# Will this change to a Trainium2 kernel pass its check?

The kernel runs 3 model parts in a row (persimmon, moonl, qwen317) on the 8 cores of one Trainium2 chip. It is written with Tile and Bass and kept as a source tree under src/, which a build step joins into one file. The check builds it, runs it in the instruction-level simulator with the race detector on, and compares the outputs with a reference. The source before the change passes.

## The change

~~~diff
--- a/src/persimmon/norm_in.py
+++ b/src/persimmon/norm_in.py
@@ -8,20 +8,21 @@
     job.touch(m.norm_cols16, m.norm_cols)
     hold(job.dve, *job.norm_cols_marks)
     job.norm_cols_ready = job.V.tick(job.dve.tensor_copy(m.norm_cols[:], m.norm_cols16[:]))
-def norm_tile(job, t, on_act=False):
-    m, dve = job.mem, job.dve
-    x = m.x[:, t, :]
-    if on_act:
-        job.touch(m.room4, m.norm_junk)
-        less, scale, ready = layer_stats_on_act(job, x, WIDTH, EPS, m.room4, m.norm_junk[:], [job.x_marks[t], job.room4_read])
-        hold(dve, ready)
-        job.room4_read = normed = job.V.tick(dve.tensor_scalar(x, x, less, scale, Op.add, Op.mult))
-        return normed
+def norm_tile(job, t):
+    m, dve, x = job.mem, job.dve, job.mem.x[:, t, :]
     job.touch(m.room)
     hold(dve, job.x_marks[t])
     mean, scale, ready = layer_stats(job, [x[:, 512 * i : 512 * i + 512] for i in range(4)], EPS, m.room)
     hold(dve, ready)
     return job.V.tick(dve.tensor_scalar(x, x, mean, scale, Op.subtract, Op.mult))
+def stats_on_act(job, t):
+    m = job.mem
+    job.touch(m.room4, m.norm_junk)
+    return layer_stats_on_act(job, m.x[:, t, :], WIDTH, EPS, m.room4, m.norm_junk[:], [job.x_marks[t]])
+def apply_stats(job, t, less, scale, ready):
+    x = job.mem.x[:, t, :]
+    hold(job.dve, ready)
+    return job.V.tick(job.dve.tensor_scalar(x, x, less, scale, Op.add, Op.mult))
 def flip_tiles(job, tiles, normed, banks, every):
     m, pe, width = job.mem, job.pe, 128 * len(tiles)
     per_bank, marks = 1024 // width, []
--- a/src/persimmon/opening.py
+++ b/src/persimmon/opening.py
@@ -4,8 +4,6 @@
 from src.persimmon.qkv import project, project_one
 from src.persimmon.rotate import Rotation, spread_rows
 from src.persimmon.rotate import tables as turn_tables
-SOON = (0, 1, 2)
-LATE = (3, 4, 5)
 class Opening:
     def __init__(self, job, vectors):
         m = self.mem = job.mem
@@ -21,11 +19,10 @@
         self.own = [plan.load_own_rows(job, half, ()) for half in range(2)]
         self.flip_banks, job.v_marks, job.qkT_marks = m.ring(6, 7), [None] * 6, [None] * 6
         self.rotation, self.sets, self.full, self.normed, self.flipped = Rotation(job), {}, {}, {}, {}
-        job.room4_read = None
     def banks(self, t):
         return self.mem.banks[t % 3], self.mem.banks[3 + t % 3]
-    def norm(self, t, on_act=False):
-        self.normed[t] = norm_in.norm_tile(self.job, t, on_act)
+    def norm(self, t):
+        self.normed[t] = norm_in.norm_tile(self.job, t)
     def turn_over(self, tiles, every):
         marks = norm_in.flip_tiles(self.job, tiles, [self.normed[t] for t in tiles], self.flip_banks, every)
         self.flipped.update(dict.fromkeys(tiles, marks))
@@ -43,33 +40,42 @@
         job, m = self.job, self.mem
         self.norm(0)
         norm_in.columns(job)
-        for t in (0, 1):
-            self.turn_over((t,), 2)
-            self.one(t, 0)
-            self.one(t, 1)
-            self.norm(t + 1)
+        self.turn_over((0,), 2)
+        self.one(0, 0)
+        spread_rows(job, self.rows.landed(), (m.banks[2], m.banks[5]))
+        turn_tables(job)
+        self.one(0, 1)
+        self.norm(1)
+        self.turn_over((1,), 2)
+        self.one(1, 0)
+        self.one(1, 1)
+        self.norm(2)
         self.one(0, 2)
         self.one(1, 2)
-        spread_rows(job, self.rows.landed(), (m.banks[2], m.banks[5]))
-        turn_tables(job)
         self.begin(0)
         self.turn_over((2,), 2)
         for which in range(3):
             self.one(2, which)
         self.norm(3)
         self.begin(1)
+        stats = norm_in.stats_on_act(job, 4)
+        self.norm(5)
         self.finish(0)
-        self.norm(5)
-        self.norm(4, on_act=True)
+        self.turn_over((3,), 2)
+        self.all(3)
         self.begin(2)
         self.finish(1)
-        self.turn_over(LATE, 4)
-        for t in LATE:
-            self.all(t)
-            self.flip(t - 3)
-            self.finish(t - 1)
-            if t < 5:
-                self.begin(t)
+        self.normed[4] = norm_in.apply_stats(job, 4, *stats)
+        self.turn_over((4, 5), 4)
+        self.flip(0)
+        self.all(4)
+        self.begin(3)
+        self.finish(2)
+        self.flip(1)
+        self.all(5)
+        self.begin(4)
+        self.finish(3)
+        self.flip(2)
         tables.vectors(job, self.vectors)
         self.flip(3)
         self.begin(5)
--- a/src/schedule.py
+++ b/src/schedule.py
@@ -32,7 +32,7 @@
     m_plan.load_projections(job, [projected])
     steps = p_attention.begin(job).tiles(range(6), sender(job))
     advance(steps, 3)
-    keep(job, m.banks[7], 14)
+    keep(job, m.banks[7], 4)
     opening.close(m.banks[7])
     return opening.own, steps
 def persimmon_attention_up(job):
@@ -101,8 +101,6 @@
         projection = m_project.Projection(job)
         with job.section():
             ready = m_enter.latent(job, 0, own, flipped, m.banks[6])
-            m_plan.load_down(job, [lowered])
-            q_plan.load_keys(job, [lowered])
             m_project.turn_tables(job, m.banks[4], [lowered])
             lat = m_enter.flip_latent(job, 0, ready, m.banks[7])
         x.gather(m.latent0[:], lat[:])
@@ -124,17 +122,18 @@
         with job.section():
             advance(steps, 2)
             projection.banks, projection.swap_banks = m.ring(0, 1, 7), m.ring(4)
-            job.result([m.tokens1], [projection.queries(1)])
+            asked = projection.queries(1)
+            job.result([m.tokens1], [asked])
             projection.arrange(1)
             full = projection.keys_values(1)
-            q_plan.load_weights(job, [full])
-            q_plan.load_small(job, [full])
-    return attention, steps
+            m_plan.load_down(job, [lowered, asked])
+            q_plan.load_keys(job, [lowered, asked])
+    return attention, steps, full
 def send_y0(job, buffer, half):
     rows = getattr(job.mem, f"rows{half}")
     job.exchange.to_first(lambda r: buffer[r], rows[:])
     job.sp.dma_start(buffer[0], rows[:])
-def moonl_attention(job, attention, steps):
+def moonl_attention(job, attention, steps, projected):
     m, x = job.mem, job.exchange
     received = numbered(m, "recv", range(5))
     narrow = lambda t: t[:, : m_config.WIDTH]
@@ -168,12 +167,14 @@
         job.act.preload_act_table_set("silu_and_others")
         for half in range(2):
             with job.section():
-                if half == 0:
-                    q_prepare.tables(job)
                 full = gate_up.blocks(half, range(m_config.HIDDEN_BLOCKS))
                 job.result([getattr(m, f"tokens{half}")], [full])
                 if half:
                     q_plan.load_values(job, [full])
+                    q_prepare.tables(job)
+                else:
+                    q_plan.load_weights(job, [projected])
+                    q_plan.load_small(job, [projected])
     return gate_up, y0
 def moonl_down(job, gate_up):
     m, x = job.mem, job.exchange
@@ -222,8 +223,7 @@
     q_plan.place(job.mem)
     with job.tc.manual_schedule():
         persimmon_attention_up(job)
-        attention, steps = persimmon_down_moonl_entry(job)
-        gate_up, y0 = moonl_attention(job, attention, steps)
+        gate_up, y0 = moonl_attention(job, *persimmon_down_moonl_entry(job))
         y1 = moonl_down(job, gate_up)
         with job.tc.If(job.rank < 1):
             for half in range(2):
~~~

## Review

Nothing has been printed besides the change itself. The change splits the on_act norm of tile 4, reorders the opening, and moves several loads in schedule.py. What do the first lines of src/schedule.py import, and what do they set as sections, results and waits?

~~~text
$ cat -n src/schedule.py | sed -n '1,80p'
1	from src.common.arena import BF16
2	from src.common.attend import advance, finish
3	from src.common.warm import keep
4	from src.moonl import attention as m_attention
5	from src.moonl import config as m_config
6	from src.moonl import enter as m_enter
7	from src.moonl import middle as m_middle
8	from src.moonl import mlp as m_mlp
9	from src.moonl import plan as m_plan
10	from src.moonl import project as m_project
11	from src.moonl import tail as m_tail
12	from src.persimmon import attention as p_attention
13	from src.persimmon import middle as p_middle
14	from src.persimmon import mlp as p_mlp
15	from src.persimmon import opening as p_opening
16	from src.persimmon import plan as p_plan
17	from src.persimmon import tail as p_tail
18	from src.qwen317 import attend as q_attend
19	from src.qwen317 import enter as q_enter
20	from src.qwen317 import finish as q_finish
21	from src.qwen317 import plan as q_plan
22	from src.qwen317 import prepare as q_prepare
23	from src.qwen317 import project as q_project
24	def numbered(m, name, numbers):
25	    return [getattr(m, f"{name}{i}") for i in numbers]
26	def sender(job):
27	    return lambda tile: getattr(job.mem, f"send{tile % 3}")
28	def persimmon_opening(job):
29	    m = job.mem
30	    opening = p_opening.Opening(job, p_plan.VECTORS + m_plan.VECTORS + q_plan.VECTORS)
31	    projected = opening.projections()
32	    m_plan.load_projections(job, [projected])
33	    steps = p_attention.begin(job).tiles(range(6), sender(job))
34	    advance(steps, 3)
35	    keep(job, m.banks[7], 14)
36	    opening.close(m.banks[7])
37	    return opening.own, steps
38	def persimmon_attention_up(job):
39	    m, x = job.mem, job.exchange
40	    received = numbered(m, "recv", range(6))
41	    with job.section():
42	        own, steps = persimmon_opening(job)
43	    with x.block([*(r[:] for r in received), m.gathered0[:], m.gathered1[:]], sends=8):
44	        for t in range(6):
45	            if t == 4:
46	                with job.section():
47	                    advance(steps, 1)
48	                    p_middle.flip_half(job, 0, normed, (m.banks[0], m.banks[1]))
49	                x.gather(m.gathered0[:], m.flipped0[:])
50	            with job.section():
51	                if t == 3:
52	                    advance(steps, 3)
53	                    normed = p_middle.norm_rows(job, 0, own[0], m.ring(0, 1, 7))
54	                _, rows, copies = finish(steps)
55	                job.result([rows], copies)
56	            x.scatter(received[t][:], rows[:])
57	        assert next(steps, None) is None
58	        up = p_mlp.Up(job)
59	        with job.section():
60	            up.blocks(0, range(0, 1))
61	            normed = p_middle.norm_rows(job, 1, own[1], m.ring(6, 7))
62	            up.blocks(0, range(1, 4))
63	            p_middle.flip_half(job, 1, normed, (m.banks[4], m.banks[5]))
64	        x.gather(m.gathered1[:], m.flipped1[:])
65	        with job.section():
66	            up.blocks(0, range(4, 8))
67	        with job.section():
68	            raised = up.blocks(1, range(8))
69	            m_plan.load_gate_up(job, [raised])
70	            m_plan.load_attention(job, [raised])
71	            m_attention.silence_copy(job)
72	    job.up_ready = up.ready
73	def own_rows(job, half):
74	    return getattr(job.mem, f"rows{half}")[: m_config.rows(half), : m_config.WIDTH]
75	def enter_moonl(job, half):
76	    m = job.mem
77	    job.tail_marks[half] = p_tail.rows_out(job, half, m.ring(6, 7))[-1:]
78	    return m_enter.norm(job, half, own_rows(job, half), job.tail_marks[half], m.entry_normed)
79	def persimmon_down_moonl_entry(job):
80	    m, x = job.mem, job.exchange
~~~

The printed schedule lines do not show how the opening orders its engines. What does src/persimmon/opening.py do in one, all, flip, begin, finish and the run before the change?

~~~text
$ cat -n src/persimmon/opening.py | sed -n '1,80p'
1	from src.common import norms, tables
2	from src.common.stream import Batch
3	from src.persimmon import norm_in, plan
4	from src.persimmon.qkv import project, project_one
5	from src.persimmon.rotate import Rotation, spread_rows
6	from src.persimmon.rotate import tables as turn_tables
7	SOON = (0, 1, 2)
8	LATE = (3, 4, 5)
9	class Opening:
10	    def __init__(self, job, vectors):
11	        m = self.mem = job.mem
12	        self.job, self.vectors = job, vectors
13	        plan.load_inputs(job)
14	        tables.build(job)
15	        self.rows = Batch(job, job.act, "rows_landed")
16	        plan.load_rows(job, self.rows)
17	        job.act.preload_act_table_set("natural_log_exp_and_others")
18	        norms.constants(job)
19	        plan.load_weights(job)
20	        plan.load_bias_rows(job)
21	        self.own = [plan.load_own_rows(job, half, ()) for half in range(2)]
22	        self.flip_banks, job.v_marks, job.qkT_marks = m.ring(6, 7), [None] * 6, [None] * 6
23	        self.rotation, self.sets, self.full, self.normed, self.flipped = Rotation(job), {}, {}, {}, {}
24	        job.room4_read = None
25	    def banks(self, t):
26	        return self.mem.banks[t % 3], self.mem.banks[3 + t % 3]
27	    def norm(self, t, on_act=False):
28	        self.normed[t] = norm_in.norm_tile(self.job, t, on_act)
29	    def turn_over(self, tiles, every):
30	        marks = norm_in.flip_tiles(self.job, tiles, [self.normed[t] for t in tiles], self.flip_banks, every)
31	        self.flipped.update(dict.fromkeys(tiles, marks))
32	    def one(self, t, which):
33	        self.full[t] = project_one(self.job, t, which, self.flipped[t], self.banks(t)[which == 2])
34	    def all(self, t):
35	        self.full[t] = project(self.job, t, self.flipped[t], *self.banks(t))
36	    def begin(self, t):
37	        self.sets[t] = self.rotation.begin(t, self.full[t], *self.banks(t))
38	    def finish(self, t):
39	        self.rotation.finish(self.sets[t])
40	    def flip(self, t, bank=None):
41	        self.rotation.flip(t, self.sets[t], bank or self.flip_banks.next())
42	    def projections(self):
43	        job, m = self.job, self.mem
44	        self.norm(0)
45	        norm_in.columns(job)
46	        for t in (0, 1):
47	            self.turn_over((t,), 2)
48	            self.one(t, 0)
49	            self.one(t, 1)
50	            self.norm(t + 1)
51	        self.one(0, 2)
52	        self.one(1, 2)
53	        spread_rows(job, self.rows.landed(), (m.banks[2], m.banks[5]))
54	        turn_tables(job)
55	        self.begin(0)
56	        self.turn_over((2,), 2)
57	        for which in range(3):
58	            self.one(2, which)
59	        self.norm(3)
60	        self.begin(1)
61	        self.finish(0)
62	        self.norm(5)
63	        self.norm(4, on_act=True)
64	        self.begin(2)
65	        self.finish(1)
66	        self.turn_over(LATE, 4)
67	        for t in LATE:
68	            self.all(t)
69	            self.flip(t - 3)
70	            self.finish(t - 1)
71	            if t < 5:
72	                self.begin(t)
73	        tables.vectors(job, self.vectors)
74	        self.flip(3)
75	        self.begin(5)
76	        self.flip(4)
77	        return self.full[5]
78	    def close(self, bank):
79	        self.finish(5)
80	        self.flip(5, bank)
~~~

The printed lines showed the old opening order: tile t projects into bank t modulo 3 and bank 3 plus t modulo 3, flips alternate over banks 6 and 7. What does src/persimmon/rotate.py do in tables, spread_rows, begin and finish, and with which waits?

~~~text
$ cat -n src/persimmon/rotate.py | sed -n '1,80p'
1	from concourse import mybir
2	from src.common.norms import inverse_root
3	from src.common.order import Ring, hold
4	from src.persimmon.config import EPS, HEAD, SCALE, TILES, TURN
5	Op, Act = mybir.AluOpType, mybir.ActivationFunctionType
6	AX = mybir.AxisListType
7	PARTS = ((slice(0, TURN), slice(TURN, 2 * TURN), -1.0), (slice(TURN, 2 * TURN), slice(0, TURN), 1.0))
8	def spread_rows(job, landed, banks):
9	    m, pe = job.mem, job.pe
10	    job.touch(m.ones, m.small_rows, m.qkv_bias, m.head_gain, *(b.pair for b in banks))
11	    job.ones_ready = job.V.tick(job.dve.memset(m.ones[:], 1.0))
12	    hold(pe, job.ones_ready, landed)
13	    pe.matmul(banks[0].f32, m.ones[:1, :], m.small_rows[:, :512], start=True, stop=True)
14	    full = job.P.tick(pe.matmul(banks[1].f32[:, :384], m.ones[:1, :], m.small_rows[:, 512:], start=True, stop=True))
15	    hold(job.dve, full)
16	    banks[0].free = job.V.tick(job.dve.tensor_copy(m.qkv_bias[:, :512], banks[0].f32))
17	    hold(job.act, full)
18	    job.act.activation(m.qkv_bias[:, 512:], banks[1].f32[:, :256], Act.Copy)
19	    gains = m.head_gain[:].rearrange("p j e -> p (j e)")
20	    banks[1].free = job.A.tick(job.act.activation(gains, banks[1].f32[:, 256:384], Act.Copy))
21	    job.spread_marks = [banks[0].free, banks[1].free, landed]
22	def tables(job):
23	    m, pool, G = job.mem, job.pool, job.G
24	    job.touch(m.turn_a, m.turn_b, m.angles, m.head_gain)
25	    hold(pool, *job.spread_marks)
26	    cos, sin = m.angles[:, 0], m.angles[:, 1]
27	    for j, scale in ((0, SCALE), (1, 1.0)):
28	        every = lambda cut: m.head_gain[:, j, cut].unsqueeze(1).broadcast_to([128, TILES, cut.stop - cut.start])
29	        rest = slice(2 * TURN, HEAD)
30	        for to, other, sign in PARTS:
31	            pool.tensor_tensor(m.turn_a[:, :, j, to], cos, every(to), Op.mult)
32	            last = G.tick(pool.tensor_tensor(m.turn_b[:, :, j, to], sin, every(other), Op.mult))
33	            hold(pool, last)
34	            last = G.tick(pool.tensor_scalar(m.turn_b[:, :, j, to], m.turn_b[:, :, j, to], sign * scale, None, Op.mult))
35	        last = G.tick(pool.tensor_copy(m.turn_a[:, :, j, rest], every(rest)))
36	        if scale != 1.0:
37	            hold(pool, last)
38	            last = G.tick(pool.tensor_scalar(m.turn_a[:, :, j, :], m.turn_a[:, :, j, :], scale, None, Op.mult))
39	    job.turn_ready = last
40	class Scratch:
41	    def __init__(self, m, i):
42	        self.qk, self.turned, self.squares = (getattr(m, f"{n}{i}") for n in ("qk", "turned", "squares"))
43	        self.crossed, self.qkr, self.sums = (getattr(m, f"{n}{i}") for n in ("crossed", "qkr", "qk_sums"))
44	        self.tensors = (self.qk, self.turned, self.squares, self.crossed, self.qkr, self.sums)
45	        self.squared = self.reduced = self.summed = self.flipped = self.ready = None
46	class Rotation:
47	    def __init__(self, job):
48	        self.job, self.sets = job, Ring([Scratch(job.mem, i) for i in range(2)])
49	    def begin(self, t, full, qk_bank, v_bank):
50	        job, m, s = self.job, self.job.mem, self.sets.next()
51	        dve, act, pool = job.dve, job.act, job.pool
52	        job.touch(m.qkv_bias, m.v, m.turn_a, m.turn_b, qk_bank.pair, v_bank.pair, *s.tensors)
53	        hold(dve, full, s.squared, s.summed, *job.spread_marks)
54	        flat = s.qk[:].rearrange("p h e -> p (h e)")
55	        qk = qk_bank.free = job.V.tick(dve.tensor_tensor(flat, qk_bank.f32, m.qkv_bias[:, :512], Op.add))
56	        hold(act, qk, s.reduced)
57	        s.squared = job.A.tick(act.activation(s.squares[:], s.qk[:], Act.Square))
58	        v_bank.free = job.V.tick(dve.tensor_tensor(m.v[:, t, :], v_bank.f32[:, :256], m.qkv_bias[:, 512:], Op.add))
59	        job.v_marks[t] = v_bank.free
60	        four = lambda ap: ap.rearrange("p (j h) e -> p j h e", j=2)
61	        spread = lambda ap: ap.unsqueeze(2).broadcast_to([128, 2, 4, ap.shape[-1]])
62	        hold(pool, qk, job.turn_ready, s.ready)
63	        turned = job.G.tick(pool.tensor_tensor(four(s.turned[:]), four(s.qk[:]), spread(m.turn_a[:, t]), Op.mult))
64	        for to, other, _ in PARTS:
65	            crossed = four(s.crossed[:, :, to])
66	            last = job.G.tick(pool.tensor_tensor(crossed, four(s.qk[:, :, other]), spread(m.turn_b[:, t, :, to]), Op.mult))
67	        hold(pool, turned, last)
68	        both = s.turned[:, :, : 2 * TURN]
69	        s.summed = job.G.tick(pool.tensor_tensor(both, both, s.crossed[:], Op.add))
70	        return s
71	    def finish(self, s):
72	        job, dve = self.job, self.job.dve
73	        sums, scale = s.sums[:, :8], s.sums[:, 8:]
74	        hold(dve, s.squared)
75	        s.reduced = job.V.tick(dve.tensor_reduce(sums, s.squares[:], AX.X, Op.add))
76	        ready = inverse_root(job, scale, sums, 1.0 / HEAD, EPS, s.reduced)
77	        hold(dve, ready, s.summed, s.flipped)
78	        out = s.qkr[:].rearrange("p (h e) -> p h e", h=8)
79	        spread = scale.unsqueeze(2).broadcast_to([128, 8, HEAD])
80	        s.ready = job.V.tick(dve.tensor_tensor(out, s.turned[:], spread, Op.mult))
~~~

The opening lines did not show the norm code around the split. What do the whole lines of src/persimmon/norm_in.py show of room4, norm_junk, flip_tiles and their waits?

~~~text
$ cat -n src/persimmon/norm_in.py | sed -n '1,60p'
1	from concourse import mybir
2	from src.common.norms import layer_stats, layer_stats_on_act
3	from src.common.order import hold
4	from src.persimmon.config import BLOCKS, EPS, WIDTH
5	Op, Act = mybir.AluOpType, mybir.ActivationFunctionType
6	def columns(job):
7	    m = job.mem
8	    job.touch(m.norm_cols16, m.norm_cols)
9	    hold(job.dve, *job.norm_cols_marks)
10	    job.norm_cols_ready = job.V.tick(job.dve.tensor_copy(m.norm_cols[:], m.norm_cols16[:]))
11	def norm_tile(job, t, on_act=False):
12	    m, dve = job.mem, job.dve
13	    x = m.x[:, t, :]
14	    if on_act:
15	        job.touch(m.room4, m.norm_junk)
16	        less, scale, ready = layer_stats_on_act(job, x, WIDTH, EPS, m.room4, m.norm_junk[:], [job.x_marks[t], job.room4_read])
17	        hold(dve, ready)
18	        job.room4_read = normed = job.V.tick(dve.tensor_scalar(x, x, less, scale, Op.add, Op.mult))
19	        return normed
20	    job.touch(m.room)
21	    hold(dve, job.x_marks[t])
22	    mean, scale, ready = layer_stats(job, [x[:, 512 * i : 512 * i + 512] for i in range(4)], EPS, m.room)
23	    hold(dve, ready)
24	    return job.V.tick(dve.tensor_scalar(x, x, mean, scale, Op.subtract, Op.mult))
25	def flip_tiles(job, tiles, normed, banks, every):
26	    m, pe, width = job.mem, job.pe, 128 * len(tiles)
27	    per_bank, marks = 1024 // width, []
28	    job.touch(m.table16, m.norm_cols)
29	    hold(pe, job.tables_ready, *normed)
30	    for first in range(0, BLOCKS, per_bank):
31	        bank, ks = banks.next(), range(first, min(first + per_bank, BLOCKS))
32	        job.touch(bank.pair)
33	        hold(pe, bank.free)
34	        for k in ks:
35	            for j, t in enumerate(tiles):
36	                at = width * (k - first) + 128 * j
37	                src = m.x[:, t, :].rearrange("p (c k) -> p k c", k=BLOCKS)[:, k, :]
38	                last = pe.transpose(bank.b16[:, at : at + 128], src, job.ident)
39	        full = job.P.tick(last)
40	        on_dve = first // per_bank % every == every - 1
41	        hold(job.dve if on_dve else job.act, full, job.norm_cols_ready)
42	        for k in ks:
43	            out = m.hT[:, k, 128 * tiles[0] : 128 * tiles[0] + width]
44	            src = bank.b16[:, width * (k - first) : width * (k - first) + width]
45	            gain, bias = m.norm_cols[:, 0, k : k + 1], m.norm_cols[:, 1, k : k + 1]
46	            if on_dve:
47	                bank.free = job.V.tick(job.dve.tensor_scalar(out, src, gain, bias, Op.mult, Op.add))
48	            else:
49	                bank.free = job.A.tick(job.act.activation(out, src, Act.Identity, bias=bias, scale=gain))
50	            marks.append(bank.free)
51	    return marks
~~~

norm_in.py lines 14 to 19 showed the old tile 4 waits, and line 3 imports hold from src/common/order.py. What do hold, Mark and Clock there count and compare?

~~~text
$ cat -n src/common/order.py | sed -n '1,40p'
1	from typing import NamedTuple
2	class Mark(NamedTuple):
3	    sem: object
4	    n: int
5	class Clock:
6	    def __init__(self, tc, name):
7	        self.sem, self.n = tc.alloc_semaphore(name), 0
8	    def tick(self, inst):
9	        inst.then_inc(self.sem, 1)
10	        self.n += 1
11	        return Mark(self.sem, self.n)
12	def hold(engine, *marks):
13	    for m in marks:
14	        if m is not None:
15	            engine.wait_ge(m.sem, m.n)
16	class Ring:
17	    def __init__(self, items):
18	        self.items, self.k = list(items), 0
19	    def next(self):
20	        self.k += 1
21	        return self.items[(self.k - 1) % len(self.items)]
22	class Slot:
23	    def __init__(self, t):
24	        self.t, self.free = t, None
~~~

norm_in.py line 2 imports both layer statistics functions from src/common/norms.py. Which engines write room and room4 there, and with which waits?

~~~text
$ cat -n src/common/norms.py | sed -n '1,60p'
1	from concourse import mybir
2	from src.common.order import hold
3	Act = mybir.ActivationFunctionType
4	EPS = {1e-5: 0, 1e-6: 1}
5	def constants(job):
6	    job.touch(job.mem.eps)
7	    for eps, at in EPS.items():
8	        job.eps_ready = job.V.tick(job.dve.memset(job.mem.eps[:, at : at + 1], eps))
9	def inverse_root(job, out, src, scale, eps, ready):
10	    act, A = job.act, job.A
11	    job.touch(job.mem.eps)
12	    hold(act, ready, job.eps_ready)
13	    last = A.tick(act.activation(out, src, Act.Ln, bias=job.mem.eps[: out.shape[0], EPS[eps] : EPS[eps] + 1], scale=scale))
14	    hold(act, last)
15	    return A.tick(act.activation(out, out, Act.Exp, scale=-0.5))
16	def layer_stats(job, parts, eps, room):
17	    dve, V = job.dve, job.V
18	    for i, part in enumerate(parts):
19	        last = V.tick(dve.bn_stats(room[:, 6 * i : 6 * i + 6], part))
20	    hold(dve, last)
21	    last = V.tick(dve.bn_aggr(room[:, 24:26], room[:, : 6 * len(parts)]))
22	    return room[:, 24:25], room[:, 26:27], inverse_root(job, room[:, 26:27], room[:, 25:26], 1.0, eps, last)
23	def layer_stats_on_act(job, x, n, eps, room, junk, arrived):
24	    act, A = job.act, job.A
25	    hold(act, *arrived)
26	    last = A.tick(act.activation(junk, x, Act.Identity, accum_out=room[:, 0:1]))
27	    hold(act, last)
28	    last = A.tick(act.mul(room[:, 1:2], room[:, 0:1], -1.0 / n))
29	    hold(act, last)
30	    last = A.tick(act.activation(junk, x, Act.Square, bias=room[:, 1:2], accum_out=room[:, 2:3]))
31	    return room[:, 1:2], room[:, 3:4], inverse_root(job, room[:, 3:4], room[:, 2:3], 1.0 / n, eps, last)
~~~

schedule.py line 21 imports q_plan from src/qwen317/plan.py. Which offsets, phases and waits do load_keys, load_weights and load_small use there?

~~~text
$ cat -n src/qwen317/plan.py | sed -n '1,80p'
1	import numpy as np
2	from src.common.arena import BF16, F32
3	EIGHT = ("core_a", "core_b", "hbm")
4	SHARDS = {
5	    **{f"qwen317_w_{n}": (None, EIGHT) for n in "qkv"},
6	    **{f"qwen317_{n}_past": (None, EIGHT, None, None) for n in "kv"},
7	    "qwen317_w_o": (EIGHT, None),
8	}
9	VECTORS = ["qwen317_g_a"]
10	def place(mem):
11	    put = mem.place
12	    put("kcache", (128, 16, 512), BF16, 106496, (7, 11))
13	    put("wqkv3", (128, 16, 512), BF16, 57344, (8, 11))
14	    put("wo3", (128, 2, 2048), BF16, 49152, (8, 11))
15	    put("vcache", (128, 16, 4, 128), BF16, 73728, (10, 11))
16	    put("spread_q", (128, 16, 32), BF16, 98304, (9, 11))
17	    put("spread_p", (128, 4, 16, 32), BF16, 99328, (9, 11))
18	    put("gain3", (32, 2, 128), BF16, 206432, (8, 11))
19	    put("angles3", (32, 2, 64), BF16, 206944, (8, 11))
20	    put("turn3", (32, 2, 2, 128), F32, 207200, (8, 11))
21	    put("pick", (32, 2), F32, 209248, (8, 11))
22	    put("x3", (16, 2048), F32, 0, (11, 11))
23	    put("h3", (16, 2048), BF16, 8192, (11, 11))
24	    put("h3T", (128, 16, 32), BF16, 23424, (11, 11))
25	    put("qk3", (32, 2, 128), F32, 12800, (11, 11))
26	    put("v3", (32, 128), F32, 13824, (11, 11))
27	    put("turned3", (32, 2, 128), F32, 14336, (11, 11))
28	    put("crossed3", (32, 2, 128), F32, 15360, (11, 11))
29	    put("junk3", (32, 128), F32, 16384, (11, 11))
30	    put("qkr3", (32, 2, 128), BF16, 16896, (11, 11))
31	    put("stats3", (32, 16), F32, 17408, (11, 11))
32	    put("p3", (32, 512), BF16, 17472, (11, 11))
33	    put("mix3", (32, 128), F32, 18496, (11, 11))
34	    put("mixr3", (32, 128), BF16, 19008, (11, 11))
35	    put("mixT3", (128, 32), BF16, 19264, (11, 11))
36	    put("y3", (16, 2048), BF16, 19328, (11, 11))
37	def load_keys(job, after):
38	    m = job.mem
39	    job.touch(m.kcache)
40	    src = job.ins["qwen317_k_past"].rearrange("b o (p j) e -> p (b o) (j e)", j=4)
41	    job.kcache_marks = [job.stream.load(m.kcache[:, 4 * i : 4 * i + 4, :], src[:, 4 * i : 4 * i + 4], after) for i in range(4)]
42	def load_values(job, after):
43	    m = job.mem
44	    job.touch(m.vcache)
45	    src = job.ins["qwen317_v_past"].rearrange("b o (p j) e -> p (b o) j e", j=4)
46	    job.vcache_marks = [job.stream.load(m.vcache[:, 4 * i : 4 * i + 4], src[:, 4 * i : 4 * i + 4], after) for i in range(4)]
47	def load_weights(job, after):
48	    m, load = job.mem, job.stream.load
49	    job.touch(m.wqkv3, m.wo3)
50	    job.wqkv3_marks = []
51	    for n, at, width in (("q", 0, 256), ("k", 256, 128), ("v", 384, 128)):
52	        w = job.ins[f"qwen317_w_{n}"].rearrange("(k p) c -> p k c", p=128)
53	        job.wqkv3_marks.append(load(m.wqkv3[:, :, at : at + width], w, after))
54	    wo = job.ins["qwen317_w_o"].rearrange("(k p) c -> p k c", p=128)
55	    job.wo3_mark = load(m.wo3[:], wo, after)
56	def load_small(job, after):
57	    m, ins, load = job.mem, job.ins, job.stream.load
58	    job.touch(m.gain3, m.angles3, m.pick)
59	    job.small3_marks = []
60	    for j, n in enumerate(("g_qn", "g_kn")):
61	        g = ins[f"qwen317_{n}"].rearrange("(o c) -> o c", o=1).broadcast_to([32, 128])
62	        job.small3_marks.append(load(m.gain3[:, j, :], g, after))
63	    for j, n in enumerate(("cos", "sin")):
64	        job.small3_marks.append(load(m.angles3[:, j, :], ins[f"qwen317_{n}"].broadcast_to([32, 64]), after))
65	    pick = job.nc.inline_tensor((np.arange(32)[:, None] % 2 == np.arange(2)[None, :]).astype(np.float32), name="pick")
66	    job.small3_marks.append(load(m.pick[:], pick[:, :], after))
~~~

src/qwen317/plan.py lines 37 to 66 showed that load_keys, load_weights and load_small pass the marks in after on to job.stream.load. Hazards: finish(4) appears nowhere in the changed projections(), so flip(4) may use stale qkr; scratch and bank reuse; bank 7 under keep; late kcache and weight loads; q_prepare.tables. What does flip in src/persimmon/rotate.py read and hold?

~~~text
$ cat -n src/persimmon/rotate.py | sed -n '71,110p'
71	    def finish(self, s):
72	        job, dve = self.job, self.job.dve
73	        sums, scale = s.sums[:, :8], s.sums[:, 8:]
74	        hold(dve, s.squared)
75	        s.reduced = job.V.tick(dve.tensor_reduce(sums, s.squares[:], AX.X, Op.add))
76	        ready = inverse_root(job, scale, sums, 1.0 / HEAD, EPS, s.reduced)
77	        hold(dve, ready, s.summed, s.flipped)
78	        out = s.qkr[:].rearrange("p (h e) -> p h e", h=8)
79	        spread = scale.unsqueeze(2).broadcast_to([128, 8, HEAD])
80	        s.ready = job.V.tick(dve.tensor_tensor(out, s.turned[:], spread, Op.mult))
81	    def flip(self, t, s, bank):
82	        job, m, pe = self.job, self.job.mem, self.job.pe
83	        job.touch(m.qkT, m.table16, bank.pair, s.qkr)
84	        hold(pe, s.ready, bank.free)
85	        for j in range(4):
86	            last = pe.transpose(bank.b16[:, 128 * j : 128 * j + 128], s.qkr[:, 128 * j : 128 * j + 128], job.ident)
87	        s.flipped = job.P.tick(last)
88	        hold(job.act, s.flipped)
89	        src = bank.b16[:, :512].rearrange("p (j i) -> p j i", j=4)
90	        bank.free = job.A.tick(job.act.activation(m.qkT[:, :, 128 * t : 128 * t + 128], src, Act.Copy))
91	        job.qkT_marks[t] = bank.free
~~~

Lines 81 to 91 showed that flip waits for s.ready and copies s.qkr into qkT for tile t, and line 80 in finish is the writer of s.qkr there. Is finish of the rotation, or a write of qkr, called from any other line of src/ that would make up for the missing finish(4)?

~~~text
$ grep -rnE '\.finish\(|qkr\b|"qkr|s\.ready|\.sets\b|(qk|turned|squares|crossed|qkr|qk_sums)\{i\}' src
src/qwen317/plan.py:30:    put("qkr3", (32, 2, 128), BF16, 16896, (11, 11))
src/persimmon/opening.py:23:        self.rotation, self.sets, self.full, self.normed, self.flipped = Rotation(job), {}, {}, {}, {}
src/persimmon/opening.py:37:        self.sets[t] = self.rotation.begin(t, self.full[t], *self.banks(t))
src/persimmon/opening.py:39:        self.rotation.finish(self.sets[t])
src/persimmon/opening.py:41:        self.rotation.flip(t, self.sets[t], bank or self.flip_banks.next())
src/persimmon/opening.py:61:        self.finish(0)
src/persimmon/opening.py:65:        self.finish(1)
src/persimmon/opening.py:70:            self.finish(t - 1)
src/persimmon/opening.py:79:        self.finish(5)
src/persimmon/opening.py:82:        self.job.result([self.mem.x, self.mem.hT], [self.sets[5].flipped])
src/persimmon/plan.py:27:        put(f"qk{i}", (128, 8, 64), F32, 156672 + 2048 * i, (0, 0))
src/persimmon/plan.py:28:        put(f"turned{i}", (128, 8, 64), F32, 160768 + 2048 * i, (0, 0))
src/persimmon/plan.py:29:        put(f"squares{i}", (128, 8, 64), F32, 164864 + 2048 * i, (0, 0))
src/persimmon/plan.py:30:        put(f"crossed{i}", (128, 8, 32), F32, 168960 + 1024 * i, (0, 0))
src/persimmon/plan.py:31:        put(f"qkr{i}", (128, 512), BF16, 171008 + 1024 * i, (0, 0))
src/persimmon/plan.py:32:        put(f"qk_sums{i}", (128, 16), F32, 192256 + 64 * i, (0, 0))
src/persimmon/rotate.py:43:        self.crossed, self.qkr, self.sums = (getattr(m, f"{n}{i}") for n in ("crossed", "qkr", "qk_sums"))
src/persimmon/rotate.py:44:        self.tensors = (self.qk, self.turned, self.squares, self.crossed, self.qkr, self.sums)
src/persimmon/rotate.py:48:        self.job, self.sets = job, Ring([Scratch(job.mem, i) for i in range(2)])
src/persimmon/rotate.py:50:        job, m, s = self.job, self.job.mem, self.sets.next()
src/persimmon/rotate.py:62:        hold(pool, qk, job.turn_ready, s.ready)
src/persimmon/rotate.py:78:        out = s.qkr[:].rearrange("p (h e) -> p h e", h=8)
src/persimmon/rotate.py:80:        s.ready = job.V.tick(dve.tensor_tensor(out, s.turned[:], spread, Op.mult))
src/persimmon/rotate.py:83:        job.touch(m.qkT, m.table16, bank.pair, s.qkr)
src/persimmon/rotate.py:84:        hold(pe, s.ready, bank.free)
src/persimmon/rotate.py:86:            last = pe.transpose(bank.b16[:, 128 * j : 128 * j + 128], s.qkr[:, 128 * j : 128 * j + 128], job.ident)
~~~

The grep showed calls of self.finish only at opening.py lines 61, 65, 70 and 79, with line 39 passing them on to the rotation, and qkr written only at rotate.py lines 78 to 80, so the changed order has no finish(4). What does keep in src/common/warm.py write to bank 7, and does it wait for the last reader?

~~~text
$ cat -n src/common/warm.py | sed -n '1,20p'
1	from src.common.order import hold
2	def keep(job, bank, n):
3	    if n:
4	        job.touch(job.mem.table16, bank.pair)
5	        hold(job.pe, job.tables_ready, bank.free)
6	        for _ in range(n):
7	            job.pe.matmul(bank.f32, job.ident, job.mem.table16[:, :512], start=True, stop=True)
~~~

keep holds bank.free. The plan lines did not show who consumes the moved Qwen loads. What do the functions of src/qwen317/prepare.py hold, and which engines write turn3 and read kcache?

~~~text
$ cat -n src/qwen317/prepare.py | sed -n '1,65p'
1	from concourse import mybir
2	from src.common.order import hold
3	from src.qwen317.config import SCALE
4	Op = mybir.AluOpType
5	def flip_keys(job, sequences, banks):
6	    m, pe = job.mem, job.pe
7	    job.touch(m.kcache, m.table16)
8	    for pair in range(sequences.start // 2, sequences.stop // 2):
9	        bank = banks.next()
10	        job.touch(bank.pair)
11	        hold(pe, bank.free, job.kcache_marks[pair // 2])
12	        for i in range(8):
13	            src = m.kcache[:, 2 * pair + i // 4, 128 * (i % 4) : 128 * (i % 4) + 128]
14	            last = pe.transpose(bank.b16[:, 128 * i : 128 * i + 128], src, job.ident)
15	        full = job.P.tick(last)
16	        dst = m.kcache[:, 2 * pair : 2 * pair + 2, :].rearrange("p b k -> p (b k)")
17	        if pair % 2:
18	            hold(job.act, full)
19	            bank.free = job.A.tick(job.act.activation(dst, bank.b16, mybir.ActivationFunctionType.Copy))
20	        else:
21	            hold(job.dve, full)
22	            bank.free = job.V.tick(job.dve.tensor_copy(dst, bank.b16))
23	        job.key_marks[pair] = bank.free
24	def tables(job):
25	    m, pool, G = job.mem, job.pool, job.G
26	    job.touch(m.gain3, m.angles3, m.turn3)
27	    hold(pool, *job.small3_marks)
28	    for j, scale in ((0, SCALE), (1, 1.0)):
29	        for part, sign in ((0, -scale), (1, scale)):
30	            to, other = slice(64 * part, 64 * part + 64), slice(64 - 64 * part, 128 - 64 * part)
31	            a, b = m.turn3[:, 0, j, to], m.turn3[:, 1, j, to]
32	            pool.tensor_tensor(a, m.gain3[:, j, to], m.angles3[:, 0, :], Op.mult)
33	            last = G.tick(pool.tensor_tensor(b, m.gain3[:, j, other], m.angles3[:, 1, :], Op.mult))
34	            hold(pool, last)
35	            pool.tensor_scalar(a, a, scale, None, Op.mult)
36	            job.turn3_ready = G.tick(pool.tensor_scalar(b, b, sign, None, Op.mult))
37	def clear(job, after):
38	    m, pool = job.mem, job.pool
39	    job.touch(m.spread_q, m.spread_p)
40	    hold(pool, *after)
41	    pool.memset(m.spread_q[:], 0.0)
42	    job.cleared = job.G.tick(pool.memset(m.spread_p[:], 0.0))
~~~

flip_keys holds kcache_marks and tables holds small3_marks. The dropped finish(4) decides the forecast. Does the check report a mismatch in the outputs, or does another hazard stop the run first?

## Verdict

1. The change reorders the opening, splits the norm of tile 4, and moves loads and q_prepare.tables.
2. The old loop (opening.py 67 to 72) called finish(t - 1), so t = 5 gave finish(4) before flip(4) at line 76. The new body lists finish(0) to finish(3); close has finish(5) at line 79. finish(4) is lost, and the grep found no other call.
3. Rotation has two scratch sets (rotate.py 48), so tiles 0, 2 and 4 share one. flip(4) holds s.ready (line 84), still the mark of finish(2), and transposes qkr written by finish(2) into the qkT columns of tile 4. The mark is met and the bytes are written: no deadlock, race or unwritten read. Tile 4 gets the queries and keys of tile 2.
4. Banks: begin(t - 3) comes before each reuse, and flip(0) and flip(1) precede finish(2) and finish(3). Bank 7: keep holds bank.free (warm.py 5).
5. room4 and norm_junk serve one tile; apply_stats holds ready, and flip_tiles holds normed[4].
6. Loads: kcache waits for lowered and asked; flip_keys holds kcache_marks, and tables holds small3_marks. wqkv3 and wo3 hold the keys_values mark as before.
7. The engine of gather and Tile's order across sections were not read, so those stay open with low weight. The lost finish(4) weighs most: wrong values.

Forecast: wrong values.

## The check

~~~text
tile_stack_persimmon_moonl_qwen317.py: 39 modules, 1852 lines
Relative error of output 0 in the simulator: 6.971e-02
Relative error of output 1 in the simulator: 6.820e-02
Relative error of output 2 in the simulator: 1.512e-01
E   AssertionError: relative error 6.971303e-02 > 2e-2 in output 0
E   assert 0.06971303305665406 < 0.02
1 failed
~~~

## Finding the cause

The check ended with a relative error of 6.971e-02 in output 0 and reported no race, deadlock or bad read. The lost finish(4) is the suspected cause. Does the changed src/persimmon/opening.py hold a finish(4) anywhere?

~~~text
$ cat -n src/persimmon/opening.py | sed -n '36,92p'
36	        self.rotation.finish(self.sets[t])
37	    def flip(self, t, bank=None):
38	        self.rotation.flip(t, self.sets[t], bank or self.flip_banks.next())
39	    def projections(self):
40	        job, m = self.job, self.mem
41	        self.norm(0)
42	        norm_in.columns(job)
43	        self.turn_over((0,), 2)
44	        self.one(0, 0)
45	        spread_rows(job, self.rows.landed(), (m.banks[2], m.banks[5]))
46	        turn_tables(job)
47	        self.one(0, 1)
48	        self.norm(1)
49	        self.turn_over((1,), 2)
50	        self.one(1, 0)
51	        self.one(1, 1)
52	        self.norm(2)
53	        self.one(0, 2)
54	        self.one(1, 2)
55	        self.begin(0)
56	        self.turn_over((2,), 2)
57	        for which in range(3):
58	            self.one(2, which)
59	        self.norm(3)
60	        self.begin(1)
61	        stats = norm_in.stats_on_act(job, 4)
62	        self.norm(5)
63	        self.finish(0)
64	        self.turn_over((3,), 2)
65	        self.all(3)
66	        self.begin(2)
67	        self.finish(1)
68	        self.normed[4] = norm_in.apply_stats(job, 4, *stats)
69	        self.turn_over((4, 5), 4)
70	        self.flip(0)
71	        self.all(4)
72	        self.begin(3)
73	        self.finish(2)
74	        self.flip(1)
75	        self.all(5)
76	        self.begin(4)
77	        self.finish(3)
78	        self.flip(2)
79	        tables.vectors(job, self.vectors)
80	        self.flip(3)
81	        self.begin(5)
82	        self.flip(4)
83	        return self.full[5]
84	    def close(self, bank):
85	        self.finish(5)
86	        self.flip(5, bank)
87	        tables.columns(self.job, bank)
88	        self.job.result([self.mem.x, self.mem.hT], [self.sets[5].flipped])
~~~

In lines 39 to 88 of the changed opening.py, finish is called for 0, 1, 2, 3 and 5, not for 4, and line 78 holds flip(2). Does the check pass once finish(4) stands between flip(2) and tables.vectors, as in the old loop?

The check names a relative error of 6.971303e-02 in output 0, with no race, deadlock or bad read. In src/persimmon/opening.py the change unrolled the loop over LATE and lost its last finish(t - 1), the finish(4) of t = 5. Rotation (rotate.py line 48) has two scratch sets, so tiles 0, 2 and 4 share the first. begin(4) at line 76 writes fresh qk, squares and turned there, but qkr is written by finish alone. flip(4) at line 82 holds s.ready, still the mark of finish(2), and transposes the qkr of tile 2 into the qkT columns of tile 4. Attention then uses the queries and keys of tile 2 for tile 4, and the error likely travels on into outputs 1 and 2.

~~~diff
--- a/src/persimmon/opening.py
+++ b/src/persimmon/opening.py
@@ -76,6 +76,7 @@
         self.begin(4)
         self.finish(3)
         self.flip(2)
+        self.finish(4)
         tables.vectors(job, self.vectors)
         self.flip(3)
         self.begin(5)
~~~

The kernel likely passes: finish(4) follows begin(4), whose squares and turned it reads, and flip(2), whose flipped mark it holds before writing qkr, and it precedes flip(4). The three relative errors likely fall below 2e-2, with no race reported.

~~~text
tile_stack_persimmon_moonl_qwen317.py: 39 modules, 1853 lines
Relative error of output 0 in the simulator: 3.855e-03
Relative error of output 1 in the simulator: 5.333e-03
Relative error of output 2 in the simulator: 5.064e-03
1 passed
~~~

## Why

In src/persimmon/opening.py the change unrolled the loop over LATE and lost finish(4). Rotation in src/persimmon/rotate.py alternates two scratch sets, so tiles 2 and 4 share one. finish writes qkr and renews s.ready. Without finish(4), flip(4) waited on the s.ready mark left by finish(2), and tile 2's qkr, transposed, went into tile 4's columns of qkT. The check reported only wrong numbers: a relative error of 6.971e-02 in output 0, against a limit of 2e-2. With the single line finish(4) added after flip(2), the check passed, with 3.855e-03 in output 0.

In the source before the change and in the version that passed, each opening tile's finish stands between its begin and its flip; in the failing version tile 4 had a begin and a flip, but no finish.

Read before the verdict: src/schedule.py:1-80, src/persimmon/opening.py:1-80, src/persimmon/rotate.py:1-80, src/persimmon/norm_in.py:1-60, src/common/order.py:1-40, src/common/norms.py:1-60, src/qwen317/plan.py:1-80, src/persimmon/rotate.py:71-110, src/common/warm.py:1-20, src/qwen317/prepare.py:1-65.
